# Will this change to a Trainium2 kernel pass its check?

The kernel runs 4 model parts in a row (eva02, gmlpl, whispd, pythia410) on the 8 cores of one Trainium2 chip. It is written with Tile and Bass and kept as a source tree under src/, which a build step joins into one file. The check builds it, runs it in the instruction-level simulator with the race detector on, and compares the outputs with a reference. The source before the change passes.

## The change

~~~diff
--- a/src/common/kit.py
+++ b/src/common/kit.py
@@ -13,10 +13,13 @@
     fill: object = None
     ropes: object = None
     mem: object = None
+    gates: dict = field(default_factory=dict)
     vecs: dict = field(default_factory=dict)
     @property
     def nc(self):
         return self.tc.nc
+    def gate(self, stage, ins):
+        self.gates.setdefault(stage, ins)
     def buf(self, name):
         return self.arena.get(name)
 
--- a/src/common/matmul.py
+++ b/src/common/matmul.py
@@ -1,8 +1,10 @@
 from src.common.dims import ACT, ALU
 def chain(kit, out, pairs, tile_position=None, start=True, stop=True):
-    pairs = list(pairs)
+    pairs, first = list(pairs), None
     for i, (lhsT, rhs) in enumerate(pairs):
-        kit.nc.tensor.matmul(out, lhsT, rhs, start=start and i == 0, stop=stop and i == len(pairs) - 1, tile_position=tile_position)
+        ins = kit.nc.tensor.matmul(out, lhsT, rhs, start=start and i == 0, stop=stop and i == len(pairs) - 1, tile_position=tile_position)
+        first = first or ins
+    return first
 def copy_out(kit, engine, out, ps):
     if engine == "act":
         kit.nc.scalar.copy(out, ps)
--- a/src/common/reduce.py
+++ b/src/common/reduce.py
@@ -4,6 +4,5 @@
 def add_up(kit, ps, every, turn, biases, ones):
     nc = kit.nc
     terms = [(turn, every[:, r, :]) for r in range(CORES)] + [(ones, b) for b in biases]
-    for i, (lhsT, rhs) in enumerate(terms):
-        nc.tensor.matmul(ps, lhsT, rhs, start=i == 0, stop=i == len(terms) - 1)
+    return [nc.tensor.matmul(ps, lhsT, rhs, start=i == 0, stop=i == len(terms) - 1) for i, (lhsT, rhs) in enumerate(terms)][0]
 
--- a/src/common/tokens.py
+++ b/src/common/tokens.py
@@ -6,15 +6,9 @@
     def one(i, at):
         lhsT, rhs, first, last = terms[i]
         base = LOW * (i % 2)
-        nc.tensor.matmul(ps[base : base + own, at], lhsT, rhs[:, at], start=first, stop=last, tile_position=(0, base), skip_group_check=True)
-    if halves_last:
-        for at in cols:
-            for i in range(len(terms)):
-                one(i, at)
-    else:
-        for i in range(len(terms)):
-            for at in cols:
-                one(i, at)
+        return nc.tensor.matmul(ps[base : base + own, at], lhsT, rhs[:, at], start=first, stop=last, tile_position=(0, base), skip_group_check=True)
+    order = [(i, at) for at in cols for i in range(len(terms))] if halves_last else [(i, at) for i in range(len(terms)) for at in cols]
+    return [one(i, at) for i, at in order][0]
 def added(kit, out, x, ps, own, tmp, cols):
     for at in cols:
         kit.nc.vector.tensor_tensor(out=tmp[:own, at], in0=x[:, at], in1=ps[:own, at], op=ALU.add)
--- a/src/eva02/down.py
+++ b/src/eva02/down.py
@@ -14,7 +14,8 @@
         raw, hg = kit.buf(f"eva02.hidall.{x}#{t}"), kit.buf(f"eva02.hg.{x}#{t}")
         nc.vector.tensor_tensor(out=hg[:], in0=raw[:, :, :own], in1=gains[:, :, t].unsqueeze(2).to_broadcast([HP, CORES, own]), op=ALU.mult)
         for r in range(CORES):
-            nc.tensor.matmul(gram[:], raw[:, r, :own], raw[:, r, :], start=t == 0 and r == 0, stop=t == HT - 1 and r == CORES - 1)
+            ins = nc.tensor.matmul(gram[:], raw[:, r, :own], raw[:, r, :], start=t == 0 and r == 0, stop=t == HT - 1 and r == CORES - 1)
+            kit.gate(f"e.down.{x}", ins)
         yield Work(0.5)
         if t == HT - 1:
             mv = statistics(kit, gram, own)
--- a/src/eva02/mix.py
+++ b/src/eva02/mix.py
@@ -9,7 +9,8 @@
     mixall, wo, x1, n2, h2T = kit.buf(f"eva02.mixall.{x}"), kit.buf("eva02.wo"), *(kit.buf(f"eva02.{n}.{x}") for n in ("xb", "n2", "h2T"))
     yield Wait(3.0)
     ps = kit.arena.bank(bank, [128, D], FP32, "wo")
-    tokens.products(kit, ps, own, HALVES, ((mixall[:, r, :], wo[:, r, :], r < 2, r >= CORES - 2) for r in range(CORES)), halves_last=True)
+    first = tokens.products(kit, ps, own, HALVES, ((mixall[:, r, :], wo[:, r, :], r < 2, r >= CORES - 2) for r in range(CORES)), halves_last=True)
+    kit.gate(f"e.mix.{x}", first)
     yield Work(2.2)
     tokens.added(kit, x1[:], x1[:], ps, own, x1, HALVES)
     mv = norm.row_stats(kit, x1[:], own, D, EPS)
--- a/src/eva02/mlp.py
+++ b/src/eva02/mlp.py
@@ -14,7 +14,8 @@
         for half in range(2):
             for i, ps in enumerate((gate, up)):
                 out = ps[:].rearrange("p (r j) -> p r j", j=own)
-                chain(kit, out, ((w[i][:, 4 * half + c, cols], h2[half][:, :, c, :]) for c in range(CH // 2)), start=half == 0, stop=half == 1)
+                first = chain(kit, out, ((w[i][:, 4 * half + c, cols], h2[half][:, :, c, :]) for c in range(CH // 2)), start=half == 0, stop=half == 1)
+                kit.gate(f"e.mlp.{x}", first)
                 yield Work(4 * n / 1950)
         sg = sgs.take()
         nc.scalar.activation(sg[:], gate[:], ACT.Silu, bias=kit.vecs["eva02.b_gate"][:, t : t + 1])
--- a/src/gmlpl/gate.py
+++ b/src/gmlpl/gate.py
@@ -26,7 +26,8 @@
         out = ps[m][:, t0 - part.t0 :] if i >= part.source and part.t0 else ps[m][:]
         cols = slice(t0 if i >= part.source and part.t0 else part.t0, part.t0 + n)
         lhsT = kit.buf(f"gmlpl.vn.{i}")[:rows, 128 * m : 128 * m + 128]
-        nc.tensor.matmul(out, lhsT, wT[:rows, i, cols], start=i == 0, stop=True, skip_group_check=True)
+        ins = nc.tensor.matmul(out, lhsT, wT[:rows, i, cols], start=i == 0, stop=True, skip_group_check=True)
+        kit.gate(f"g.gate.{x}", ins)
     def gate(m):
         at = slice(part.t0, part.t0 + n)
         nc.vector.scalar_tensor_tensor(out=side[:], in0=ps[m][:], scalar=kit.vecs["gmlpl.g_s"][:, m : m + 1], in1=term[:, m, at], op0=ALU.mult, op1=ALU.add)
--- a/src/gmlpl/inproj.py
+++ b/src/gmlpl/inproj.py
@@ -22,7 +22,8 @@
     yield Wait(4.0)
     for i, (s0, rows) in enumerate(sources):
         ps, at = banks.take([rows, CHANNELS], FP32, "v"), s0 - part.t0
-        chain(kit, ps[:], [(ROWS.ones(kit, rows), kit.vecs["gmlpl.b_v"])] + [(flat[:, c, at : at + rows], wv[:, c, :]) for c in range(CH)])
+        first = chain(kit, ps[:], [(ROWS.ones(kit, rows), kit.vecs["gmlpl.b_v"])] + [(flat[:, c, at : at + rows], wv[:, c, :]) for c in range(CH)])
+        kit.gate(f"g.in.{x}", first)
         nc.scalar.activation(vg[:rows, i, :], ps[:], ACT.Gelu_apprx_tanh)
         nc.vector.bn_stats(out=stats[:rows, i, :], in_=vg[:rows, i, :])
         yield Work(1.4)
--- a/src/gmlpl/out.py
+++ b/src/gmlpl/out.py
@@ -27,7 +27,8 @@
     total = kit.buf(f"gmlpl.sum.{o}")
     ps = kit.arena.bank(bank, [out.rows, SLICE], FP32, "gsum")
     ident, ones = kit.consts.ident[: out.rows, : out.rows], ROWS.ones(kit, out.rows)
-    reduce.add_up(kit, ps[:], kit.buf(f"gmlpl.partall.{o}"), ident, [kit.vecs["gmlpl.b_out"]], ones)
+    first = reduce.add_up(kit, ps[:], kit.buf(f"gmlpl.partall.{o}"), ident, [kit.vecs["gmlpl.b_out"]], ones)
+    kit.gate(f"g.out.{o}", first)
     copy_out(kit, "act", total[:], ps[:])
     yield Work(0.7)
 
--- a/src/schedule.py
+++ b/src/schedule.py
@@ -93,53 +93,55 @@
     kit.stream.pump("eva02.wup")
     vectors(kit)
     BLOCKS.turn(kit, 7)
-    kit.stream.pump("eva02.wdown#5")
     rest = {"r.attend": e_attend.run(kit, pr), "r.mix": e_mix.run(kit, pr, 4, 6, 2)}
     rest |= {"r.mlp": e_mlp.run(kit, pr, Banks(kit.arena, 4, 4), 6.0), "r.down": e_down.run(kit, pr, 4, 6, 4.0)}
     fill.add("rest", *(marked(*item) for item in rest.items()))
     fill.chain(e_attend.run(kit, pb))
     enter(kit, "e.mix")
     fill.chain(e_mix.run(kit, pb, 0, 2, 2))
+    kit.stream.pump("eva02.wdown#1", kit.gates["e.mix.b"])
     enter(kit, "e.mlp")
-    kit.stream.pump("gmlpl.wpos")
-    g_prep.lower(kit)
     fill.add("terms", e_terms.run(kit, 6, 7))
     fill.chain(e_mlp.run(kit, pb, Banks(kit.arena, 0, 4), 4.0))
+    kit.stream.pump("gmlpl.wpos", kit.gates["e.mlp.b"])
+    g_prep.lower(kit)
     fill.add("spatial", g_prep.turn(kit, Banks(kit.arena, 6, 2)), g_prep.terms(kit, Banks(kit.arena, 6, 2)))
     fill.finish("terms")
     enter(kit, "e.down")
-    fill.chain(e_down.run(kit, pb, 0, 2, 3.0))
+    fill.chain(e_down.run(kit, pb, 0, 2, 1.0))
+    w_prep.send_memory(kit)
     kit.wires.gather(y0[:, 0:64, :], kit.buf("eva02.y.b")[:], "R p f -> S R p f")
     fill.add("mask", w_prep.causal(kit, 6))
     fill.finish("spatial")
     fill.reach("r.attend")
     enter(kit, "g.in")
     g_plan.COLS.widen(kit)
-    kit.stream.pump("gmlpl.wu")
+    kit.stream.pump("gmlpl.wu", kit.gates["e.down.b"])
     fill.chain(g_inproj.gather(kit, Banks(kit.arena, 2, 2)))
     fill.chain(g_inproj.side_half(kit, gb, Banks(kit.arena, 0, 2), g_config.SOURCES[:2]))
     fill.chain(g_inproj.gate_half(kit, gb, Banks(kit.arena, 2, 2)))
     fill.reach("r.mix")
     enter(kit, "g.gate")
-    kit.stream.pump("whispd.wcv")
+    kit.stream.pump("whispd.wcv", kit.gates["g.in.b"])
     fill.chain(g_gate.run(kit, gb, 0, 0.5, True))
     fill.reach("r.mlp")
     enter(kit, "g.out")
     g_prep.picks(kit)
     w_plan.COLS.widen(kit)
-    kit.stream.pump("whispd.wcq")
+    kit.stream.pump("whispd.wcq", kit.gates["g.gate.b"])
     fill.chain(g_out.run(kit, g_config.ODD, 0, 3.5))
     kit.wires.gather(kit.buf("whispd.x")[:].rearrange("p (r f) -> p r f", f=g_config.SLICE), kit.buf("gmlpl.sum.odd")[:], "R p f -> S p R f")
     fill.finish("rest")
     enter(kit, "w.self")
     w_prep.compact(kit)
     fill.add("source", w_prep.source(kit, 6))
-    kit.stream.pump("whispd.wdown")
+    kit.stream.pump("whispd.wo2", kit.gates["g.out.odd"])
     kit.consts.turned_rows(kit)
     fill.finish("mask")
     kit.wires.gather(y0[:, 64:80, :], kit.buf("eva02.y.r")[:], "R p f -> S R p f")
     fill.chain(w_self.run(kit))
     fill.finish("source")
+    kit.stream.pump("whispd.wdown", kit.gates["w.heads.q"])
     fill.add("gmlp", g_inproj.side_half(kit, gc, Banks(kit.arena, 6, 2), g_config.SOURCES[2:]), g_inproj.gate_half(kit, gc, Banks(kit.arena, 6, 2)), g_gate.run(kit, gc, 6, 3.0, False), *(g_out.run(kit, o, 6, 4.0) for o in g_config.OTHERS))
     results.split_rows(kit, kit.outs[0], y0, [(row, 0, 8, j0, n) for part, base in ((pb, 0), (pr, 64)) for row, n, j in part.pieces for j0 in [base + j]])
     enter(kit, "w.cross")
--- a/src/whispd/common.py
+++ b/src/whispd/common.py
@@ -21,7 +21,8 @@
         for i in range(2):
             at = slot(kit, i)
             lhsT, rhs = (w[:, c, at], hT[:, c, :]) if c < CH else (bias[:, at], HEAD_ROWS.ones(kit, N))
-            nc.tensor.matmul(ps[HD * i : HD * i + HD, :], lhsT, rhs, start=c == 0, stop=c == CH, skip_group_check=True)
+            ins = nc.tensor.matmul(ps[HD * i : HD * i + HD, :], lhsT, rhs, start=c == 0, stop=c == CH, skip_group_check=True)
+            kit.gate("w.heads." + name, ins)
     copy_out(kit, engine, out[:], ps[:])
 def divided(kit, mixT, out, sums):
     inv = kit.buf("whispd.inv")
@@ -35,6 +36,7 @@
     for j in range(CORES // 2):
         for lhsT, rhs in ((every[:, 2 * j, :], w[:, j, :]), (every[:HD, 2 * j + 1, :], w2[:, j, :])):
             for at in COLS:
-                nc.tensor.matmul(ps[:, at], lhsT, rhs[:, at], start=False, stop=j == CORES // 2 - 1 and lhsT.shape[0] == HD)
+                ins = nc.tensor.matmul(ps[:, at], lhsT, rhs[:, at], start=False, stop=j == CORES // 2 - 1 and lhsT.shape[0] == HD)
+                kit.gate(f"w.proj.{bias.offset}", ins)
     nc.vector.tensor_tensor(out=out, in0=x, in1=ps[:, :D], op=ALU.add)
 
--- a/src/whispd/plan.py
+++ b/src/whispd/plan.py
@@ -21,7 +21,7 @@
     heads = [("w" + n, (P, CH, TRIO), BF16, "g.in" if n in ("ck", "cv") else "g.out", "w.self" if n in ("ck", "cv") else "w.self" if n in "qkv" else "w.cross") for n in ("q", "k", "v", "cq", "ck", "cv")]
     one = heads + [
         ("mem", (96, 2, D), BF16, "boot", "e.attend"),
-        ("memT", (P, CH, PART), BF16, "boot", "e.mix"),
+        ("memT", (P, CH, PART), BF16, "boot", "e.down"),
         ("wcv2", (P, CH, P), BF16, "w.self", "w.self"),
         ("bcv2", (1, P), BF16, "w.self", "w.self"),
         ("ckT", (P, MEM), BF16, "w.self", "w.cross"),
--- a/src/whispd/prep.py
+++ b/src/whispd/prep.py
@@ -14,7 +14,8 @@
             kit.nc.tensor.transpose(ps[:, c, :], mem[:, half, c::CH], kit.consts.ident[:96, :96])
         copy_out(kit, "act" if half else "dve", memT[:, :, 96 * half : 96 * half + 96], ps[:])
         yield Work(0.9)
-    kit.wires.gather(kit.mem[:, :, :, :], memT[:], "R p c m -> S R p c m")
+def send_memory(kit):
+    kit.wires.gather(kit.mem[:, :, :, :], kit.buf("whispd.memT")[:], "R p c m -> S R p c m")
 def compact(kit):
     for i in range(2):
         at, to = common.slot(kit, i), slice(HD * i, HD * i + HD)
~~~

## Review

The diff adds a second argument to kit.stream.pump in src/schedule.py and moves several pump calls, but shows neither the signature nor the item order. Where is pump defined, and where else is it, the gate store or a stream name such as eva02.wdown used in src?

~~~text
$ grep -rnE 'pump|stream|\.gate\(|send_memory|kit\.mem\b|add_dep|memT' src
src/gmlpl/load.py:3:def stream(kit):
src/gmlpl/load.py:5:        kit.stream.add("gmlpl." + name, lambda: [(kit.buf("gmlpl." + name)[:], src)])
src/schedule.py:7:from src.common.stream import Stream
src/schedule.py:50:        kit.stream = Stream(kit)
src/schedule.py:54:        kit.mem = tc.nc.dram_tensor("mem_all", [CORES, 128, 6, 192], BF16)
src/schedule.py:55:        dsts = [kit.buf(b.name)[:] for b in landing] + [y0[:, :, :], y1[:, :, :], kit.mem[:, :, :, :]]
src/schedule.py:69:    kit.stream.now(kit.nc.sync, ["vec.rows"], BLOCKS.moves(kit))
src/schedule.py:71:    for load in (e_load.stream, g_load.stream, w_load.stream, p_load.stream):
src/schedule.py:74:    sp, load = kit.nc.sync, kit.stream.now
src/schedule.py:93:    kit.stream.pump("eva02.wup")
src/schedule.py:96:    kit.stream.pump("eva02.wdown#5")
src/schedule.py:104:    kit.stream.pump("gmlpl.wpos")
src/schedule.py:118:    kit.stream.pump("gmlpl.wu")
src/schedule.py:124:    kit.stream.pump("whispd.wcv")
src/schedule.py:130:    kit.stream.pump("whispd.wcq")
src/schedule.py:137:    kit.stream.pump("whispd.wdown")
src/schedule.py:162:    kit.stream.pump("pythia410.wdown")
src/common/kit.py:12:    stream: object = None
src/common/stream.py:17:    def pump(self, last, gate=None):
src/common/consts.py:40:            kit.stream.now(dma, ["c." + name], [(flat, src[:, :])])
src/whispd/plan.py:24:        ("memT", (P, CH, PART), BF16, "boot", "e.mix"),
src/whispd/load.py:4:    kit.stream.now(kit.nc.sync, ["whispd.mem"], [(tile[:], kit.ins["whispd_mem"].rearrange("(t p) d -> p t d", p=96))])
src/whispd/load.py:5:def stream(kit):
src/whispd/load.py:7:        kit.stream.add("whispd." + name, lambda: [(kit.buf("whispd." + name)[:], src)])
src/whispd/prep.py:9:    mem, memT = kit.buf("whispd.mem"), kit.buf("whispd.memT")
src/whispd/prep.py:12:        ps = banks.take([P, CH, 96], BF16, "memT")
src/whispd/prep.py:15:        copy_out(kit, "act" if half else "dve", memT[:, :, 96 * half : 96 * half + 96], ps[:])
src/whispd/prep.py:17:    kit.wires.gather(kit.mem[:, :, :, :], memT[:], "R p c m -> S R p c m")
src/whispd/prep.py:27:        kit.nc.sync.dma_start(out=part[:], in_=kit.mem[2 * g : 2 * g + 2].rearrange("r p c m -> p r c m"))
src/pythia410/load.py:5:def stream(kit):
src/pythia410/load.py:6:    add, ins = kit.stream.add, kit.ins
src/eva02/load.py:5:    sp, act, ins, load = kit.nc.sync, kit.nc.scalar, kit.ins, kit.stream.now
src/eva02/load.py:17:    sp, ins, load = kit.nc.sync, kit.ins, kit.stream.now
src/eva02/load.py:23:def stream(kit):
src/eva02/load.py:25:        kit.stream.add(name, lambda: [(kit.buf(name)[:], src)])
~~~

The grep placed pump at src/common/stream.py line 17, already with a gate parameter that the printed src/schedule.py calls leave unset. What does pump do with the gate, and on which queue and in what order does it issue the loads?

~~~text
$ cat -n src/common/stream.py | sed -n '1,60p'
1	from concourse import mybir
2	TURNS = 20
3	class Stream:
4	    def __init__(self, kit):
5	        self.kit, self.loads, self.count = kit, [], 0
6	        self.sems = [kit.tc.alloc_semaphore(f"load{i}") for i in range(TURNS)]
7	    def now(self, engine, names, moves):
8	        kit, sem = self.kit, self.sems[self.count % TURNS]
9	        self.count += 1
10	        tiles, moves = [kit.buf(n) for n in names], list(moves)
11	        with kit.tc.tile_critical(name=f"load_{self.count}", done={(sem, 16 * len(moves)): tiles}):
12	            with kit.nc.allow_non_contiguous_dma(reason="a few values a partition"):
13	                for dst, src in moves:
14	                    engine.dma_start(out=dst, in_=src).then_inc(sem, 16)
15	    def add(self, name, moves):
16	        self.loads.append((name, moves))
17	    def pump(self, last, gate=None):
18	        assert any(name == last for name, _ in self.loads), last
19	        if gate is not None:
20	            nop, dep = self.kit.nc.sync.nop(), mybir.DependencyInfo(mybir.DependencyClass.Sync, mybir.DependencyReason.DATA)
21	            self.kit.tc.add_manual_dep(nop.ins, gate.ins.name, dep, reason="weights beside compute")
22	        while self.loads:
23	            name, moves = self.loads.pop(0)
24	            self.now(self.kit.nc.sync, [name], moves())
25	            if name == last:
26	                return
~~~

The grep listed the pump calls in src/schedule.py from line 93 to line 162 and the stream registrations at line 71. What do the lines around the first of these calls set up: the phases, the arena, and what stands before the first moved pump?

~~~text
$ cat -n src/schedule.py | sed -n '20,99p'
20	from src.gmlpl import gate as g_gate
21	from src.gmlpl import inproj as g_inproj
22	from src.gmlpl import load as g_load
23	from src.gmlpl import out as g_out
24	from src.gmlpl import plan as g_plan
25	from src.gmlpl import prep as g_prep
26	from src.pythia410 import attend as p_attend
27	from src.pythia410 import load as p_load
28	from src.pythia410 import out as p_out
29	from src.pythia410 import plan as p_plan
30	from src.pythia410 import prep as p_prep
31	from src.pythia410 import qkv as p_qkv
32	from src.vectors import BLOCKS
33	from src.whispd import cross_attn as w_cross
34	from src.whispd import load as w_load
35	from src.whispd import mlp as w_mlp
36	from src.whispd import plan as w_plan
37	from src.whispd import prep as w_prep
38	from src.whispd import self_attn as w_self
39	STAGES = (
40	    "boot", "e.qkv", "e.attend", "e.mix", "e.mlp", "e.down", "g.in", "g.gate", "g.out",
41	    "w.self", "w.cross", "w.mlp", "p.attend", "p.out", "end",
42	)
43	def run(tc, ins, outs):
44	    landing = e_plan.landing() + g_plan.landing() + w_plan.landing() + p_plan.landing()
45	    bufs = consts.plan("boot", "end") + Rows.plan() + BLOCKS.plan() + landing + e_plan.bufs() + g_plan.bufs() + w_plan.bufs() + p_plan.bufs()
46	    with ExitStack() as stack:
47	        plan = stack.enter_context(arena.opened(tc, bufs, STAGES))
48	        small = stack.enter_context(tc.tile_pool(name="small", bufs=6))
49	        kit = Kit(tc, ins, outs, plan, small, pid=tc.nc.partition_id(), fill=Fillers())
50	        kit.stream = Stream(kit)
51	        kit.fill.idle = lambda us: warm.idle(kit, us)
52	        y0 = tc.nc.dram_tensor("y0_all", [CORES, 80, e_config.D], BF16)
53	        y1 = tc.nc.dram_tensor("y1_all", [416, CORES, g_config.SLICE], BF16)
54	        kit.mem = tc.nc.dram_tensor("mem_all", [CORES, 128, 6, 192], BF16)
55	        dsts = [kit.buf(b.name)[:] for b in landing] + [y0[:, :, :], y1[:, :, :], kit.mem[:, :, :, :]]
56	        kit.wires = stack.enter_context(exchange.opened(tc, dsts, 48))
57	        stack.enter_context(tc.manual_schedule())
58	        begin(kit)
59	        layers(kit, y0, y1)
60	def enter(kit, stage):
61	    kit.arena.now = stage
62	def begin(kit):
63	    kit.consts = consts.Consts(kit)
64	    kit.consts.warm(kit)
65	    warm.idle(kit, 5.0)
66	    e_load.first(kit)
67	    w_load.memory(kit)
68	    kit.nc.gpsimd.memset(kit.buf("vec.rows")[:], 0.0)
69	    kit.stream.now(kit.nc.sync, ["vec.rows"], BLOCKS.moves(kit))
70	    e_load.owned(kit)
71	    for load in (e_load.stream, g_load.stream, w_load.stream, p_load.stream):
72	        load(kit)
73	def vectors(kit):
74	    sp, load = kit.nc.sync, kit.stream.now
75	    load(sp, ["rows"], [*e_plan.ROWS.moves(kit), *g_plan.ROWS.moves(kit), *w_plan.HEAD_ROWS.moves(kit), *w_plan.ROWS.moves(kit), *p_plan.ROWS.moves(kit)])
76	    load(sp, ["gmlpl.cols"], g_plan.COLS.moves(kit))
77	    load(sp, ["whispd.cols"], w_plan.COLS.moves(kit))
78	    load(sp, ["pythia410.cols"], p_plan.COLS.moves(kit))
79	    load(sp, ["pythia410.angle"], p_load.angles(kit))
80	def layers(kit, y0, y1):
81	    fill, pb, pr = kit.fill, e_config.PART_B, e_config.PART_R
82	    gb, gc = g_config.PART_B, g_config.PART_C
83	    kit.ropes = Ring(kit.arena, "eva02.rope", 4)
84	    enter(kit, "e.qkv")
85	    fill.chain(e_qkv.run(kit))
86	    e_boot.blanks(kit)
87	    e_plan.COLS.widen(kit)
88	    e_boot.residuals(kit)
89	    fill.add("q", e_qkv.rest_of_q(kit))
90	    fill.add("turn", w_prep.turn_memory(kit, 6))
91	    fill.finish("q", "turn")
92	    enter(kit, "e.attend")
93	    kit.stream.pump("eva02.wup")
94	    vectors(kit)
95	    BLOCKS.turn(kit, 7)
96	    kit.stream.pump("eva02.wdown#5")
97	    rest = {"r.attend": e_attend.run(kit, pr), "r.mix": e_mix.run(kit, pr, 4, 6, 2)}
98	    rest |= {"r.mlp": e_mlp.run(kit, pr, Banks(kit.arena, 4, 4), 6.0), "r.down": e_down.run(kit, pr, 4, 6, 4.0)}
99	    fill.add("rest", *(marked(*item) for item in rest.items()))
~~~

Lines 17 to 26 of src/common/stream.py showed a gated SP nop, then loads popped in registration order until the named one. Stopping at eva02.wdown#1 could leave later wdown tiles unloaded when a filler reads them. Which lines of src name wdown, wpos or wu and which tie to the terms filler?

~~~text
$ grep -rnE 'wdown|e_terms|"wpos|gmlpl\.w|"wu"' src
src/gmlpl/inproj.py:20:    hall, vg, stats, wv = *(kit.buf(f"gmlpl.{n}.{x}") for n in ("hall", "vg", "stats")), kit.buf("gmlpl.wv")
src/gmlpl/inproj.py:32:    hall, wu, ug = kit.buf(f"gmlpl.hall.{x}"), kit.buf("gmlpl.wu"), kit.buf(f"gmlpl.ug.{x}")
src/gmlpl/gate.py:8:    wT, term, every = kit.buf("gmlpl.wT"), kit.buf("gmlpl.term"), kit.buf(f"gmlpl.statall.{x}")
src/gmlpl/plan.py:26:        ("wu", (P, CH, CHANNELS), BF16, "g.in", c),
src/gmlpl/plan.py:31:        ("wpos", (P, 4, N), BF16, "e.mlp", "e.down"),
src/gmlpl/load.py:7:    whole("wpos", ins["gmlpl_w_pos0"].rearrange("(t p) s -> p t s", p=128))
src/gmlpl/load.py:9:    for name, at in (("wv", HID), ("wu", 0)):
src/gmlpl/out.py:15:    gated, w, send = kit.buf(f"gmlpl.gated.{part.name}"), kit.buf("gmlpl.wout"), kit.buf(f"gmlpl.part.{o}")
src/gmlpl/prep.py:8:    w = kit.buf("gmlpl.wpos")
src/gmlpl/prep.py:16:    nc, low, wT = kit.nc, kit.buf("gmlpl.wpos"), kit.buf("gmlpl.wT")
src/gmlpl/prep.py:24:    nc, wT, rs, rsf, ones = kit.nc, kit.buf("gmlpl.wT"), kit.buf("gmlpl.rs"), kit.buf("gmlpl.rsf"), kit.consts.ones
src/schedule.py:18:from src.eva02 import terms as e_terms
src/schedule.py:96:    kit.stream.pump("eva02.wdown#5")
src/schedule.py:104:    kit.stream.pump("gmlpl.wpos")
src/schedule.py:106:    fill.add("terms", e_terms.run(kit, 6, 7))
src/schedule.py:118:    kit.stream.pump("gmlpl.wu")
src/schedule.py:137:    kit.stream.pump("whispd.wdown")
src/schedule.py:162:    kit.stream.pump("pythia410.wdown")
src/whispd/mlp.py:11:    wup, wdown = kit.buf("whispd.wup"), kit.buf("whispd.wdown")
src/whispd/mlp.py:20:            nc.tensor.matmul(ps[:, at], hid[:, t, :], wdown[:, t, at], start=t == 0, stop=t == HT - 1)
src/whispd/plan.py:34:        ("wdown", (P, HT, D), BF16, "w.self", "w.mlp"),
src/whispd/load.py:16:    whole("wdown", ins["whispd_w_down"].rearrange("(t p) n -> p t n", p=128))
src/pythia410/plan.py:26:        ("wdown", (P, HT, D), BF16, "w.mlp", "p.out"),
src/pythia410/load.py:20:    whole("wdown", ins["pythia410_w_down"].rearrange("(t p) n -> p t n", p=128))
src/pythia410/out.py:14:    hid, w, wo, mixT, x, part = kit.buf("pythia410.hid"), kit.buf("pythia410.wdown"), kit.buf("pythia410.wo"), kit.buf("pythia410.mixT"), kit.buf("whispd.y"), kit.buf("pythia410.part")
src/eva02/down.py:8:    w = [kit.buf(f"eva02.wdown#{i}") for i in range(6)]
src/eva02/terms.py:10:    w = [kit.buf(f"eva02.wdown#{i}") for i in range(6)]
src/eva02/plan.py:27:        *((f"wdown#{k}", (HP, 4, D), BF16, "e.attend", "g.out") for k in range(2 * HT)),
src/eva02/load.py:32:        whole(f"eva02.wdown#{k}", src[:, k // 2, 4 * (k % 2) : 4 * (k % 2) + 4, :])
~~~

The grep showed src/eva02/terms.py line 10 taking all six wdown tiles, as does src/eva02/down.py line 8, while the change puts eva02.wdown#1 last in its first pump. In what order does terms.py read the tiles, and with what waits before each?

~~~text
$ cat -n src/eva02/terms.py | sed -n '1,40p'
1	from concourse import bass
2	from src.common.dims import ALU, FP32, P
3	from src.common.interleave import Wait, Work
4	from src.eva02.config import D, HCH, HT
5	from src.vectors import BLOCKS
6	HALVES = (slice(0, 512), slice(512, D))
7	ROWS = 64
8	def run(kit, bank, spread_bank):
9	    nc = kit.nc
10	    w = [kit.buf(f"eva02.wdown#{i}") for i in range(6)]
11	    own, two, every = (kit.buf("eva02." + n) for n in ("own12", "two12", "all12"))
12	    at = BLOCKS.at["eva02.g_hid"][0]
13	    gb = kit.buf("vec.cols16")[:112, at : at + 2 * HCH]
14	    ps = kit.arena.bank(bank, [2, P], FP32, "s12")
15	    for k in range(HCH):
16	        r, t = k // HT, k % HT
17	        nc.tensor.matmul(ps[:], gb[:, k::HCH], w[2 * t + r // 4][:, r % 4, bass.ds(kit.pid * P, P)], start=k == 0, stop=k == HCH - 1)
18	    nc.vector.tensor_copy(two[:, 0, :], ps[:])
19	    nc.vector.tensor_tensor(out=own[:], in0=ps[:], in1=two[:, 0, :], op=ALU.subtract)
20	    nc.vector.tensor_copy(two[:, 1, :], own[:])
21	    kit.wires.gather(every[:], two[:], "R p i f -> S p i R f")
22	    yield Work(2.0)
23	    yield Wait(4.0)
24	    sums = [every[:, i].rearrange("p r f -> p (r f)") for i in range(2)]
25	    for i, out in enumerate((kit.buf("eva02.s1"), kit.buf("eva02.s2"))):
26	        pick = kit.consts.ident[0:2, i : i + 1].to_broadcast([2, ROWS])
27	        for at in HALVES:
28	            ps = kit.arena.bank(spread_bank, [ROWS, 512], FP32, "spread")
29	            nc.tensor.matmul(ps[:], pick, sums[0][:, at], start=True, stop=False)
30	            nc.tensor.matmul(ps[:], pick, sums[1][:, at], start=False, stop=i == 0)
31	            if i == 1:
32	                nc.tensor.matmul(ps[:], kit.consts.ones[0:1, :ROWS], kit.vecs["eva02.b_down"][0:1, at], start=False, stop=True)
33	            nc.scalar.copy(out[:, at], ps[:])
34	            yield Work(0.7)
~~~

The same grep showed eva02.wdown#k registered at src/eva02/load.py line 32 inside a loop over k. What is the registration order of those six tiles and of whatever is registered around them?

~~~text
$ cat -n src/eva02/load.py | sed -n '1,34p'
1	from concourse import bass
2	from src.eva02.config import CH, D, HP, HT, KT, PARTS
3	from src.eva02.plan import COLS, FIRST
4	def first(kit):
5	    sp, act, ins, load = kit.nc.sync, kit.nc.scalar, kit.ins, kit.stream.now
6	    cs = kit.buf("eva02.cs")
7	    for i in range(KT):
8	        load(sp, [f"eva02.x#{i}"], [(kit.buf(f"eva02.x#{i}")[:], ins["eva02_x"][128 * i : 128 * i + 128, :])])
9	    kit.consts.load(kit, act)
10	    load(act, ["eva02.cs"], [(cs[:, :, 32 * i : 32 * i + 32], ins[f"eva02_{key}"].rearrange("(t p) f -> p t f", p=128)) for i, key in enumerate(("cos", "sin"))])
11	    for key in "kvq":
12	        load(act, ["eva02.w" + key], [(kit.buf("eva02.w" + key)[:], ins[f"eva02_w_{key}"].rearrange("(p c) n -> p c n", c=CH))])
13	    load(sp, ["eva02.first.cols"], FIRST.moves(kit))
14	    row = kit.buf("eva02.bqkv")
15	    load(sp, ["eva02.bqkv"], [(row[:, i, :], ins["eva02_b_" + n].rearrange("(o n) -> o n", o=1)) for i, n in enumerate("qkv")])
16	def owned(kit):
17	    sp, ins, load = kit.nc.sync, kit.ins, kit.stream.now
18	    for part in PARTS:
19	        xo = kit.buf(f"eva02.xo.{part.name}")
20	        load(sp, [f"eva02.xo.{part.name}"], [(xo[row : row + n, :], ins["eva02_x"][bass.ds(kit.pid * n + t0, n), :]) for t0, n, row in part.pieces])
21	    load(sp, ["eva02.bo"], [(kit.buf("eva02.bo")[:], ins["eva02_b_o"].rearrange("(o n) -> o n", o=1).to_broadcast([64, D]))])
22	    load(sp, ["eva02.cols"], COLS.moves(kit))
23	def stream(kit):
24	    def whole(name, src):
25	        kit.stream.add(name, lambda: [(kit.buf(name)[:], src)])
26	    ins = kit.ins
27	    whole("eva02.wo", ins["eva02_w_o"].rearrange("(k p) n -> p k n", p=128))
28	    for key in ("gate", "up"):
29	        whole("eva02.w" + key, ins[f"eva02_w_{key}"].rearrange("(p c) n -> p c n", c=CH))
30	    src = ins["eva02_w_down"].rearrange("(r t p) n -> p t r n", t=HT, p=HP)
31	    for k in range(2 * HT):
32	        whole(f"eva02.wdown#{k}", src[:, k // 2, 4 * (k % 2) : 4 * (k % 2) + 4, :])
~~~

The printed diff hands e_terms.run to fill.add and later asks fill.finish for it, and src/schedule.py line 49 builds the filler object from Fillers. Where in src are Fillers, its chain, finish and reach methods, and the Work and Wait markers defined?

~~~text
$ grep -rnE 'class (Fillers|Work|Wait|Arena|Ring|Banks|Buf)|def (chain|finish|reach|add|get|gather|bank|take|opened|idle|marked)\b' src
src/gmlpl/inproj.py:7:def gather(kit, turn_banks):
src/gmlpl/gate.py:22:    def add(m, i, s0, rows):
src/common/warm.py:3:def idle(kit, us):
src/common/interleave.py:2:class Work(float):
src/common/interleave.py:4:class Wait(float):
src/common/interleave.py:8:def marked(name, steps):
src/common/interleave.py:17:class Fillers:
src/common/interleave.py:23:    def add(self, name, *stages):
src/common/interleave.py:39:    def reach(self, mark):
src/common/interleave.py:58:    def finish(self, *names):
src/common/interleave.py:63:    def chain(self, steps):
src/common/arena.py:6:class Buf:
src/common/arena.py:51:class Arena:
src/common/arena.py:60:    def get(self, name):
src/common/arena.py:73:    def bank(self, bank, shape, dtype, name):
src/common/arena.py:76:class Banks:
src/common/arena.py:79:    def take(self, shape, dtype, name):
src/common/arena.py:83:class Ring:
src/common/arena.py:86:    def take(self):
src/common/arena.py:93:def opened(tc, bufs, stages):
src/common/stream.py:15:    def add(self, name, moves):
src/common/matmul.py:2:def chain(kit, out, pairs, tile_position=None, start=True, stop=True):
src/common/exchange.py:10:    def gather(self, dst, src, pattern):
src/common/exchange.py:15:def opened(tc, dsts, sends):
~~~

Line 17 of src/eva02/terms.py indexes tile 2*t + r//4 before any yield, and line 32 of src/eva02/load.py registers tiles in rising k. Line 17 of src/common/interleave.py holds Fillers, as the grep showed. When does chain first step the terms filler: inside e_mlp.run, or only at fill.finish?

~~~text
$ cat -n src/common/interleave.py | sed -n '1,80p'
1	from dataclasses import dataclass, field
2	class Work(float):
3	    pass
4	class Wait(float):
5	    pass
6	class Mark(str):
7	    pass
8	def marked(name, steps):
9	    yield from steps
10	    yield Mark(name)
11	@dataclass
12	class Filler:
13	    name: str
14	    steps: object
15	    ready: float = 0.0
16	@dataclass
17	class Fillers:
18	    now: float = 0.0
19	    queue: list = field(default_factory=list)
20	    open: object = None
21	    marks: set = field(default_factory=set)
22	    idle: object = None
23	    def add(self, name, *stages):
24	        self.queue.append(Filler(name, (what for steps in stages for what in steps), self.now))
25	    def step(self):
26	        f = self.open
27	        try:
28	            what = next(f.steps)
29	        except StopIteration:
30	            self.queue.remove(f)
31	            self.open = None
32	            return
33	        if isinstance(what, Mark):
34	            self.marks.add(what)
35	        elif isinstance(what, Wait):
36	            f.ready, self.open = self.now + what, None
37	        else:
38	            self.now += what
39	    def reach(self, mark):
40	        while mark not in self.marks:
41	            if self.open is None:
42	                self.open = next((f for f in self.queue if f.ready <= self.now), None)
43	            if self.open is None:
44	                self.now = min(f.ready for f in self.queue)
45	                continue
46	            self.step()
47	    def spend(self, us):
48	        end = self.now + us
49	        while self.now < end:
50	            if self.open is None:
51	                self.open = next((f for f in self.queue if f.ready <= self.now), None)
52	            if self.open is None:
53	                until = min([end, *(f.ready for f in self.queue)])
54	                self.idle(until - self.now)
55	                self.now = until
56	                continue
57	            self.step()
58	    def finish(self, *names):
59	        while left := [f for f in self.queue if f.name in names]:
60	            if self.open is None:
61	                self.open = left[0]
62	            self.step()
63	    def chain(self, steps):
64	        for what in steps:
65	            if isinstance(what, Wait):
66	                self.spend(what)
67	            else:
68	                self.now += what
~~~

The grep placed Buf at line 6 and Arena at line 51 of src/common/arena.py. How are bytes and stages mapped, and what happens when a tile such as whispd.memT or an unloaded wdown tile is fetched or shares bytes?

~~~text
$ cat -n src/common/arena.py | sed -n '1,80p'
1	from contextlib import contextmanager
2	from dataclasses import dataclass
3	from concourse import bass
4	from src.common.dims import BANK, bytes_of
5	@dataclass(frozen=True)
6	class Buf:
7	    name: str
8	    shape: tuple
9	    dtype: object
10	    first: str
11	    last: str
12	def place(bufs, stages, limit):
13	    at = {s: i for i, s in enumerate(stages)}
14	    items = []
15	    for b in bufs:
16	        lo, hi = at[b.first], at[b.last]
17	        assert lo <= hi, b
18	        items.append((b.name, bytes_of(b.shape, b.dtype), lo, hi))
19	    assert len({n for n, *_ in items}) == len(items), "two buffers of one name"
20	    keys = (
21	        lambda i: (-i[1] * (1 + i[3] - i[2]), i[0]),
22	        lambda i: (-i[1], i[2], i[0]),
23	        lambda i: (i[2], -i[3], -i[1], i[0]),
24	        lambda i: (-(i[3] - i[2]), -i[1], i[0]),
25	    )
26	    worst = []
27	    for key in keys:
28	        order = sorted(items, key=key)
29	        for _ in range(40):
30	            out, top, late = lowest(order)
31	            if top <= limit:
32	                return out
33	            worst.append((top, late))
34	            order.remove(late)
35	            order.insert(0, late)
36	    raise AssertionError(f"SBUF plan: {min(worst)} for {limit}")
37	def lowest(order):
38	    put, out, top, late = [], {}, 0, None
39	    for item in order:
40	        name, size, lo, hi = item
41	        here = 0
42	        for o, e in sorted((o, o + s) for o, s, l, h in put if l <= hi and lo <= h):
43	            if here + size <= o:
44	                break
45	            here = max(here, e)
46	        put.append((here, size, lo, hi))
47	        out[name] = here
48	        if here + size > top:
49	            top, late = here + size, item
50	    return out, top, late
51	class Arena:
52	    def __init__(self, sbuf, psum, bufs, stages, limit):
53	        self.sbuf, self.psum = sbuf, psum
54	        self.bufs = {b.name: b for b in bufs}
55	        self.offsets = place(bufs, stages, limit)
56	        self.tiles = {}
57	        self.count = 0
58	        self.at = {s: i for i, s in enumerate(stages)}
59	        self.now = stages[0]
60	    def get(self, name):
61	        if name not in self.tiles:
62	            self.tiles[name] = self.fresh(name)
63	        self.check(name)
64	        return self.tiles[name]
65	    def check(self, name):
66	        b = self.bufs[name]
67	        assert self.at[b.first] <= self.at[self.now] <= self.at[b.last], f"{name} lives from {b.first} to {b.last}, not in {self.now}"
68	    def fresh(self, name):
69	        b = self.bufs[name]
70	        self.check(name)
71	        self.count += 1
72	        return self.sbuf.tile(list(b.shape), b.dtype, name=f"{name.replace('.', '_')}_{self.count}", offset=self.offsets[name])
73	    def bank(self, bank, shape, dtype, name):
74	        self.count += 1
75	        return self.psum.tile(list(shape), dtype, name=f"ps_{name}_{self.count}", offset=bank * BANK)
76	class Banks:
77	    def __init__(self, arena, first, turns, width=1):
78	        self.arena, self.first, self.turns, self.width, self.n = arena, first, turns, width, 0
79	    def take(self, shape, dtype, name):
80	        b = self.first + (self.n % self.turns) * self.width
~~~

Lines 47 to 68 of src/common/interleave.py showed that chain steps fillers on each Wait, taking the first ready one; arena.py checks lifetimes, buffer names and the SBUF limit. Hazards: terms reads unloaded wdown#2 to #5; whispd loads after wo2; memT lifetime. What Waits do the eva02 generators yield, so that terms can open inside e_mlp.run?

~~~text
$ grep -rnE 'yield|^def run|for (half|t|n|g|h|i|x) in|def .*wait' src/eva02
src/eva02/boot.py:6:        for t in range(HT):
src/eva02/boot.py:11:    for t in range(KT):
src/eva02/boot.py:32:        xo, xb = (kit.buf(f"eva02.{n}.{part.name}") for n in ("xo", "xb"))
src/eva02/down.py:6:def run(kit, part, bank, gram_bank, wait):
src/eva02/down.py:8:    w = [kit.buf(f"eva02.wdown#{i}") for i in range(6)]
src/eva02/down.py:11:    yield Wait(wait)
src/eva02/down.py:13:    for t in range(HT):
src/eva02/down.py:18:        yield Work(0.5)
src/eva02/down.py:26:                yield Work(1.1)
src/eva02/down.py:28:            for half in HALVES:
src/eva02/down.py:30:                yield Work(1.1)
src/eva02/mix.py:7:def run(kit, part, bank, turn_bank, turns):
src/eva02/mix.py:9:    mixall, wo, x1, n2, h2T = kit.buf(f"eva02.mixall.{x}"), kit.buf("eva02.wo"), *(kit.buf(f"eva02.{n}.{x}") for n in ("xb", "n2", "h2T"))
src/eva02/mix.py:10:    yield Wait(3.0)
src/eva02/mix.py:13:    yield Work(2.2)
src/eva02/mix.py:17:    yield Wait(3.0)
src/eva02/mix.py:19:    for i in range(2):
src/eva02/mix.py:21:    yield Work(0.6)
src/eva02/mlp.py:6:def run(kit, part, banks, wait):
src/eva02/mlp.py:8:    h2, w = [kit.buf(f"eva02.h2all{i}.{x}") for i in range(2)], [kit.buf("eva02.w" + a) for a in ("gate", "up")]
src/eva02/mlp.py:10:    yield Wait(wait)
src/eva02/mlp.py:11:    for t in range(HT):
src/eva02/mlp.py:14:        for half in range(2):
src/eva02/mlp.py:18:                yield Work(4 * n / 1950)
src/eva02/terms.py:8:def run(kit, bank, spread_bank):
src/eva02/terms.py:10:    w = [kit.buf(f"eva02.wdown#{i}") for i in range(6)]
src/eva02/terms.py:11:    own, two, every = (kit.buf("eva02." + n) for n in ("own12", "two12", "all12"))
src/eva02/terms.py:22:    yield Work(2.0)
src/eva02/terms.py:23:    yield Wait(4.0)
src/eva02/terms.py:24:    sums = [every[:, i].rearrange("p r f -> p (r f)") for i in range(2)]
src/eva02/terms.py:34:            yield Work(0.7)
src/eva02/plan.py:6:FIRST = Columns("eva02.first", [(n, f"eva02_{n}", 128, CH, by_partition(CH)) for n in ("g_a", "b_a")], "boot", "e.qkv")
src/eva02/plan.py:7:COLS = Columns("eva02", [(n, f"eva02_{n}", 128, CH, by_partition(CH)) for n in ("g_m", "b_m")], "boot", "g.out")
src/eva02/plan.py:9:BLOCKS = [(f"eva02.{n}", f"eva02_{n}", HT, HP, plain) for n in ("b_gate", "b_up")] + [(f"eva02.{n}", f"eva02_{n}", HCH, HP, plain) for n in ("g_hid", "b_hid")]
src/eva02/plan.py:14:        *((f"w{n}", (P, CH, P), BF16, "boot", "e.qkv") for n in "qkv"),
src/eva02/plan.py:26:        *((f"w{n}", (P, CH, HT * HP), BF16, "e.attend", "g.gate") for n in ("gate", "up")),
src/eva02/plan.py:34:    out += [Buf(f"eva02.x#{i}", (P, D), BF16, "boot", "e.qkv") for i in range(KT)]
src/eva02/plan.py:60:        out += [Buf(f"eva02.h2all{i}.{x}", (P, CORES, CH // 2, own), BF16, "boot", last) for i in range(2)]
src/eva02/plan.py:61:        out += [Buf(f"eva02.hidall.{x}#{t}", (HP, CORES, own + 1), BF16, "boot", last) for t in range(HT)]
src/eva02/attend.py:6:def run(kit, part):
(48 lines in all)
~~~

The grep showed one Wait in src/eva02/mlp.py, line 10, before any matmul, two Waits of 3.0 in mix.py, and nothing past line 6 of attend.py because of the cut. Which Work and Wait values does attend.run yield, so that the filler clock at e_mlp.run's Wait can be worked out?

~~~text
$ cat -n src/eva02/attend.py | sed -n '1,70p'
1	from src.common.arena import Banks, Ring
2	from src.common.dims import ACT, ALU, AX, BF16, FP32
3	from src.common.interleave import Work
4	from src.common.matmul import copy_out
5	from src.eva02.config import HD, KT, N
6	def run(kit, part):
7	    x = part.name
8	    scores, turned, outs = (Banks(kit.arena, *b) for b in part.banks)
9	    rings = {n: Ring(kit.arena, f"eva02.{n}.{x}", 3) for n in ("p", "pT")}
10	    units = [(t0, rows, h) for t0, rows in part.tiles for h in range(2)]
11	    ps, mx, soft, raw, flat, out = ({} for _ in range(6))
12	    last = len(units) - 1
13	    for u in range(-2, last + 3):
14	        if u + 2 <= last:
15	            ps[u + 2] = score(kit, scores, *units[u + 2])
16	        if 0 <= u + 1 <= last:
17	            mx[u + 1] = maximum(kit, ps[u + 1], units[u + 1][1])
18	        if 0 <= u <= last:
19	            soft[u] = weights(kit, rings["p"], ps.pop(u), mx.pop(u), units[u][1])
20	            raw[u] = turn(kit, turned, soft.pop(u), units[u][1])
21	        if 0 <= u - 1 <= last:
22	            flat[u - 1] = rings["pT"].take()
23	            copy_out(kit, "act" if part.shared and u % 2 else "dve", flat[u - 1][:, :, : units[u - 1][1]], raw.pop(u - 1)[:])
24	        if 0 <= u - 2 <= last:
25	            t0, rows, h = units[u - 2]
26	            out[t0] = out.get(t0) or outs.take([128, rows], FP32, "mix")
27	            weighted(kit, out[t0], flat.pop(u - 2), rows, h)
28	            if h == 1:
29	                at = part.place(t0)
30	                copy_out(kit, "act", kit.buf(f"eva02.mixT.{x}")[:, at : at + rows], out.pop(t0)[:])
31	        yield Work(1.6)
32	    at = 0
33	    for _, own, row in part.pieces:
34	        mixT = kit.buf(f"eva02.mixT.{x}")[:, at : at + 8 * own]
35	        kit.wires.scatter(kit.buf(f"eva02.mixall.{x}")[:, :, row : row + own], mixT, "R p (S j) -> S p R j", j=own)
36	        at += 8 * own
37	def score(kit, banks, t0, rows, h):
38	    head, kT = slice(HD * h, HD * h + HD), kit.buf("eva02.kT")
39	    ps = banks.take([rows, 1024], FP32, "score")
40	    for a, b in ((0, 512), (512, N)):
41	        kit.nc.tensor.matmul(ps[:, a:b], kit.buf("eva02.qT")[head, t0 : t0 + rows], kT[head, a:b], start=True, stop=True)
42	    return ps
43	def maximum(kit, ps, rows):
44	    mx = kit.small.tile([128, 1], FP32, name="row_max")
45	    kit.nc.vector.tensor_reduce(out=mx[:rows], in_=ps[:, :N], axis=AX.X, op=ALU.max, negate=True)
46	    return mx
47	def weights(kit, ring, ps, mx, rows):
48	    nc, p, sums = kit.nc, ring.take(), kit.small.tile([128, 2], FP32, name="row_sum")
49	    nc.scalar.activation(p[:rows], ps[:, :N], ACT.Exp, bias=mx[:rows], accum_out=sums[:rows, 0:1])
50	    nc.vector.reciprocal(sums[:rows, 1:2], sums[:rows, 0:1])
51	    nc.vector.tensor_scalar(out=p[:rows], in0=p[:rows], scalar1=sums[:rows, 1:2], scalar2=None, op0=ALU.mult)
52	    return p
53	def turn(kit, banks, p, rows):
54	    ps = banks.take([128, KT, rows], BF16, "pT")
55	    for kt in range(KT):
56	        kit.nc.tensor.transpose(ps[:, kt, :], p[:rows, 128 * kt : 128 * kt + 128], kit.consts.ident[:rows, :rows])
57	    return ps
58	def weighted(kit, out, pT, rows, h):
59	    at, v = slice(HD * h, HD * h + HD), kit.buf("eva02.v")
60	    for kt in range(KT):
61	        kit.nc.tensor.matmul(out[at, :], v[:, kt, at], pT[:, kt, :rows], start=kt == 0, stop=kt == KT - 1)
~~~

Attend.run yields only Work(1.6), len(units)+4 times, two units a tile. Mix Waits of 3.0, 3.0 and mlp's 4.0 take at most 2+2+3=7 of those steps, so one tile (6 steps) opens terms, two (8) do not. How many tiles has PART_R, which src/schedule.py line 81 takes from e_config?

~~~text
$ cat -n src/eva02/config.py | sed -n '1,60p'
1	from dataclasses import dataclass
2	N, D, HEADS, HD = 640, 1024, 16, 64
3	HID = 2688
4	EPS = 1e-6
5	CH = 8
6	HT, HP = 3, 112
7	HCH = HID // HP
8	KT = N // 128
9	OWNER_ROWS = 64
10	@dataclass(frozen=True)
11	class Part:
12	    name: str
13	    own: int
14	    pieces: tuple
15	    tiles: tuple
16	    shared: bool
17	    banks: tuple
18	    @property
19	    def n(self):
20	        return 8 * self.own
21	    def place(self, token):
22	        at = 0
23	        for t0, n, _ in self.pieces:
24	            if t0 <= token < t0 + 8 * n:
25	                return at + token - t0
26	            at += 8 * n
27	        raise ValueError(token)
28	PART_B = Part(
29	    "b",
30	    64,
31	    ((128, 24, 0), (320, 40, 24)),
32	    ((128, 128), (256, 128), (384, 128), (512, 128)),
33	    True,
34	    ((0, 2, 2), (4, 2, 1), (6, 2, 1)),
35	)
36	PART_R = Part("r", 16, ((0, 16, 0),), ((0, 128),), False, ((4, 1, 2), (6, 1, 1), (7, 1, 1)))
37	PARTS = (PART_B, PART_R)
~~~

PART_R has one tile, at src/eva02/config.py line 36, so r.attend gives six steps and terms opens in e_mlp.run's Wait. The memT placement, the whispd loads after wo2 and Tile's handling of a read without a writer stay open. Does the check stop on the early read of wdown#2?

## Verdict

1. Change: the pump before e_mix stopped at eva02.wdown#5. Now it stops at #1 after e_mix; #2 to #5 follow with gmlpl.wpos, after fill.chain(e_mlp.run) (stream.py 17-26, load.py 31-32).
2. Before: all six loads were issued ahead of the terms filler. Terms is still added before e_mlp.run and can be stepped inside it.
3. Clock: attend.py line 31 yields Work(1.6) len(units)+4 times. PART_R has one tile, two units, six steps. Part b's attend has no Wait. Mix Waits of 3.0 and 3.0 spend two steps each; mlp's 4.0 spends the fifth and sixth, 3.2. With 0.8 left, r.attend ends with its Mark and r.mix yields Wait(3.0), which clears open (interleave.py 33-36). Spend then opens terms, ready since its add.
4. Fires: terms.py line 17, k=1, gives t=1, r=0, tile wdown#2, with no load issued yet. At that point PE has no load of this tile to wait for. The bytes are unwritten or an older tensor's. A refusal by Tile is possible, but likely not.
5. Gate: the nop waits for a matmul emitted earlier, so no cycle is seen in stream.py 19-21; the rest of the queue was not read.
6. Open, weighed lower: memT's longer life in place(), the order of whispd loads after wo2, and the moved mem gather.

Forecast: bad read.

## The check

~~~text
tile_stack_eva02_gmlpl_whispd_pythia410.py: 51 modules, 1962 lines
E   concourse.bass_interp.WorkerFailure: Worker process crashed during simulation: 1 (exit code 1), 2 (exit code 1), 3 (exit code 1), 4 (exit code 1), 5 (exit code 1), 6 (exit code 1), 7 (exit code 1), 8 (exit code 1)
E   Worker 1 raised RuntimeError: Attempt to read data for sbuf tensor eva02_wdown#2_183_1042 (id: 164) accessed memory that's potentially conflicting with
E     - eva02_x#4_43_191 (debug: Some(OpDebugInfo(OpDebugInfoData { op_name: None, tensorizer_id: None, filename: Some("tile_stack_eva02_gmlpl_whispd_pythia410.py"), lineno: Some(93), bass_funcname: Some("common_arena__Arena.fresh"), kernel_name: Some("test_tile_stack_eva02_gmlpl_whispd_pythia410:timed_kernel"), 
E    [len(self.mem_ids) = 320]
E   caused by RuntimeError: in instruction I-1050: OpDebugInfo(OpDebugInfoData { op_name: None, tensorizer_id: None, filename: Some("tile_stack_eva02_gmlpl_whispd_pythia410.py"), lineno: Some(1161), bass_funcname: Some("eva02_terms__run"), kernel_name: Some("test_tile_stack_eva02_gmlpl_whispd_pythia410:timed_kernel"), 
E   (The other workers' errors are in this exception's `raised`, and on stderr.)
1 failed
~~~

## Finding the cause

The run stopped on a terms read of eva02_wdown#2 at bytes of eva02_x#4, as step 4 of the verdict said; the SBUF plan did build, so memT fits. The split at whispd.wo2 stays open. In which order are the whispd weights registered?

~~~text
$ cat -n src/whispd/load.py | sed -n '1,20p'
1	from src.whispd.config import CH
2	def memory(kit):
3	    tile = kit.buf("whispd.mem")
4	    kit.stream.now(kit.nc.sync, ["whispd.mem"], [(tile[:], kit.ins["whispd_mem"].rearrange("(t p) d -> p t d", p=96))])
5	def stream(kit):
6	    def whole(name, src):
7	        kit.stream.add("whispd." + name, lambda: [(kit.buf("whispd." + name)[:], src)])
8	    ins = kit.ins
9	    for n in ("ck", "cv", "q", "k", "v", "cq"):
10	        whole("w" + n, ins["whispd_w_" + n].rearrange("(p c) n -> p c n", c=CH))
11	    for n in ("wo", "wco"):
12	        src = ins["whispd_w_" + n[1:]].rearrange("(j q) n -> q j n", q=192)
13	        whole(n, src[0:128])
14	        whole(n + "2", src[128:192])
15	    whole("wup", ins["whispd_w_up"].rearrange("(p c) n -> p c n", c=CH))
16	    whole("wdown", ins["whispd_w_down"].rearrange("(t p) n -> p t n", p=128))
~~~

The first pump of the change, after e_mix.run, names eva02.wdown#1, and terms is added before the pump that would bring tiles #2 to #5. Besides terms, which whispd code fetches wup, wdown, wo2 or other weights that now lie after wo2 in the queue?

~~~text
$ grep -rnE 'kit\.buf\(f?"whispd\.(w|b)|whispd\.w"|proj\(|heads\(' src/whispd
src/whispd/common.py:18:    nc, w, bias = kit.nc, kit.buf("whispd.w" + name), kit.vecs["whispd.b_" + name]
src/whispd/cross_attn.py:34:    common.projected(kit, 0, kit.buf("whispd.cmixall"), kit.buf("whispd.wco"), kit.buf("whispd.wco2"), kit.vecs["whispd.b_co"], x1[:], kit.buf("whispd.x2")[:])
src/whispd/mlp.py:11:    wup, wdown = kit.buf("whispd.wup"), kit.buf("whispd.wdown")
src/whispd/self_attn.py:37:    common.projected(kit, 0, kit.buf("whispd.mixall"), kit.buf("whispd.wo"), kit.buf("whispd.wo2"), kit.vecs["whispd.b_o"], x[:], kit.buf("whispd.x1")[:])
src/whispd/self_attn.py:40:    ps, w = kit.arena.bank(3, [N, P], FP32, "v"), kit.buf("whispd.wv")
src/whispd/prep.py:22:        kit.nc.gpsimd.tensor_copy(kit.buf("whispd.wcv2")[:, :, to], kit.buf("whispd.wcv")[:, :, at])
src/whispd/prep.py:23:        kit.nc.gpsimd.tensor_copy(kit.buf("whispd.bcv2")[:, to], kit.vecs["whispd.b_cv"][:, at])
src/whispd/prep.py:35:    nc, w, bias = kit.nc, kit.buf("whispd.wck"), kit.vecs["whispd.b_ck"]
~~~

The printed diff puts terms before the gated gmlpl.wpos pump, and src/gmlpl/prep.py fetches wpos at lines 8 and 16. Do the lines of src/schedule.py from e.mix on leave any other filler that reads a tile before its pump?

~~~text
$ cat -n src/schedule.py | sed -n '96,168p'
96	    rest = {"r.attend": e_attend.run(kit, pr), "r.mix": e_mix.run(kit, pr, 4, 6, 2)}
97	    rest |= {"r.mlp": e_mlp.run(kit, pr, Banks(kit.arena, 4, 4), 6.0), "r.down": e_down.run(kit, pr, 4, 6, 4.0)}
98	    fill.add("rest", *(marked(*item) for item in rest.items()))
99	    fill.chain(e_attend.run(kit, pb))
100	    enter(kit, "e.mix")
101	    fill.chain(e_mix.run(kit, pb, 0, 2, 2))
102	    kit.stream.pump("eva02.wdown#1", kit.gates["e.mix.b"])
103	    enter(kit, "e.mlp")
104	    fill.add("terms", e_terms.run(kit, 6, 7))
105	    fill.chain(e_mlp.run(kit, pb, Banks(kit.arena, 0, 4), 4.0))
106	    kit.stream.pump("gmlpl.wpos", kit.gates["e.mlp.b"])
107	    g_prep.lower(kit)
108	    fill.add("spatial", g_prep.turn(kit, Banks(kit.arena, 6, 2)), g_prep.terms(kit, Banks(kit.arena, 6, 2)))
109	    fill.finish("terms")
110	    enter(kit, "e.down")
111	    fill.chain(e_down.run(kit, pb, 0, 2, 1.0))
112	    w_prep.send_memory(kit)
113	    kit.wires.gather(y0[:, 0:64, :], kit.buf("eva02.y.b")[:], "R p f -> S R p f")
114	    fill.add("mask", w_prep.causal(kit, 6))
115	    fill.finish("spatial")
116	    fill.reach("r.attend")
117	    enter(kit, "g.in")
118	    g_plan.COLS.widen(kit)
119	    kit.stream.pump("gmlpl.wu", kit.gates["e.down.b"])
120	    fill.chain(g_inproj.gather(kit, Banks(kit.arena, 2, 2)))
121	    fill.chain(g_inproj.side_half(kit, gb, Banks(kit.arena, 0, 2), g_config.SOURCES[:2]))
122	    fill.chain(g_inproj.gate_half(kit, gb, Banks(kit.arena, 2, 2)))
123	    fill.reach("r.mix")
124	    enter(kit, "g.gate")
125	    kit.stream.pump("whispd.wcv", kit.gates["g.in.b"])
126	    fill.chain(g_gate.run(kit, gb, 0, 0.5, True))
127	    fill.reach("r.mlp")
128	    enter(kit, "g.out")
129	    g_prep.picks(kit)
130	    w_plan.COLS.widen(kit)
131	    kit.stream.pump("whispd.wcq", kit.gates["g.gate.b"])
132	    fill.chain(g_out.run(kit, g_config.ODD, 0, 3.5))
133	    kit.wires.gather(kit.buf("whispd.x")[:].rearrange("p (r f) -> p r f", f=g_config.SLICE), kit.buf("gmlpl.sum.odd")[:], "R p f -> S p R f")
134	    fill.finish("rest")
135	    enter(kit, "w.self")
136	    w_prep.compact(kit)
137	    fill.add("source", w_prep.source(kit, 6))
138	    kit.stream.pump("whispd.wo2", kit.gates["g.out.odd"])
139	    kit.consts.turned_rows(kit)
140	    fill.finish("mask")
141	    kit.wires.gather(y0[:, 64:80, :], kit.buf("eva02.y.r")[:], "R p f -> S R p f")
142	    fill.chain(w_self.run(kit))
143	    fill.finish("source")
144	    kit.stream.pump("whispd.wdown", kit.gates["w.heads.q"])
145	    fill.add("gmlp", g_inproj.side_half(kit, gc, Banks(kit.arena, 6, 2), g_config.SOURCES[2:]), g_inproj.gate_half(kit, gc, Banks(kit.arena, 6, 2)), g_gate.run(kit, gc, 6, 3.0, False), *(g_out.run(kit, o, 6, 4.0) for o in g_config.OTHERS))
146	    results.split_rows(kit, kit.outs[0], y0, [(row, 0, 8, j0, n) for part, base in ((pb, 0), (pr, 64)) for row, n, j in part.pieces for j0 in [base + j]])
147	    enter(kit, "w.cross")
148	    fill.chain(w_cross.run(kit))
149	    enter(kit, "w.mlp")
150	    fill.chain(w_mlp.run(kit))
151	    fill.finish("gmlp")
152	    at = 0
153	    for o in g_config.OTHERS:
154	        kit.wires.gather(y1[at : at + o.rows], kit.buf(f"gmlpl.sum.{o.name}")[:], "R p f -> S p R f")
155	        row, step = o.part.t0 + o.first, o.step
156	        dst = kit.outs[1][row : row + step * (o.rows - 1) + 1 : step, :]
157	        kit.nc.sync.dma_start(out=dst, in_=y1[at : at + o.rows].rearrange("p r f -> p (r f)"))
158	        at += o.rows
159	    kit.nc.sync.dma_start(out=kit.outs[1][1:192:2, :], in_=kit.buf("whispd.x")[:])
160	    y2 = kit.buf("whispd.y")
161	    for row, at in ((48, 0), (0, 48)):
162	        kit.nc.sync.dma_start(out=kit.outs[2][row : row + 48, :], in_=y2[at : at + 48, :768])
163	    p_plan.COLS.widen(kit)
164	    kit.stream.pump("pythia410.wdown")
165	    fill.add("keys", p_prep.keys(kit, 6))
166	    fill.finish("keys")
167	    enter(kit, "p.attend")
168	    p_qkv.run(kit)
~~~

The whispd order is ck, cv, q, k, v, cq, wo, wo2, wco, wco2, wup, wdown; wco is read in cross_attn.py and wup in mlp.py, after the wdown pump, so the wo2 split holds. Does ending the gated pump at eva02.wdown#5 cure the early read?

The message names a read of eva02_wdown#2 in eva02_terms__run that finds bytes of eva02_x#4. The change set it off at src/schedule.py line 102, where the pump ends at eva02.wdown#1. Tiles #2 to #5 wait for the gmlpl.wpos pump at line 106. Between them, line 105 runs e_mlp for part b, whose Wait(4.0) steps fillers. r.attend has six steps of 1.6 for the one tile of PART_R: four go in the two Waits of mix, two in this one. Then r.mix yields Wait(3.0) and terms, added at line 104, opens. Its first matmul reads #0; the second, k=1, reads 2*1+0, tile #2, at terms.py line 17. That load was not yet issued, so the bytes still belonged to eva02_x#4.

~~~diff
--- a/src/schedule.py
+++ b/src/schedule.py
@@ -99,7 +99,7 @@
     fill.chain(e_attend.run(kit, pb))
     enter(kit, "e.mix")
     fill.chain(e_mix.run(kit, pb, 0, 2, 2))
-    kit.stream.pump("eva02.wdown#1", kit.gates["e.mix.b"])
+    kit.stream.pump("eva02.wdown#5", kit.gates["e.mix.b"])
     enter(kit, "e.mlp")
     fill.add("terms", e_terms.run(kit, 6, 7))
     fill.chain(e_mlp.run(kit, pb, Banks(kit.arena, 0, 4), 4.0))
~~~

The check should pass. All six wdown loads are issued behind the e.mix.b gate and before terms is added, so its matmuls read loaded tiles. The later gated pumps stay as they are, and the whispd order that was read gives each reader its weights first.

~~~text
tile_stack_eva02_gmlpl_whispd_pythia410.py: 51 modules, 1962 lines
Relative error of output 0 in the simulator: 4.868e-03
Relative error of output 1 in the simulator: 6.221e-03
Relative error of output 2 in the simulator: 7.748e-03
Relative error of output 3 in the simulator: 8.255e-03
1 passed
~~~

## Why

The change ended the first gated pump in src/schedule.py at eva02.wdown#1 and left wdown#2 to #5 to the gmlpl.wpos pump, after fill.chain(e_mlp.run) for part b. That chain's Wait(4.0) steps fillers: r.attend runs out of steps, r.mix yields Wait(3.0), and terms opens. Its second matmul (src/eva02/terms.py line 17, k=1) reads wdown#2, whose load had not been issued. The check stopped in eva02_terms__run on a read of eva02_wdown#2 that met bytes of eva02_x#4; changing only that pump's last name to eva02.wdown#5 made it pass. In these runs, terms failed where wdown#2 to #5 were pumped after the e_mlp chain that opened it, and held where all six tiles were pumped before terms was added, as in the source before the change and the version that passed.

Read before the verdict: src/common/stream.py:1-60, src/schedule.py:20-99, src/eva02/terms.py:1-40, src/eva02/load.py:1-34, src/common/interleave.py:1-80, src/common/arena.py:1-80, src/eva02/attend.py:1-70, src/eva02/config.py:1-60.
